# Will this change to a Trainium2 kernel pass its check?

The kernel runs 3 model parts in a row (swinl, fnetl, tinyllama) on the 8 cores of one Trainium2 chip. It is written with Tile and Bass and kept as a source tree under src/, which a build step joins into one file. The check builds it, runs it in the instruction-level simulator with the race detector on, and compares the outputs with a reference. The source before the change passes.

## The change

~~~diff
--- a/src/fnetl/tokens.py
+++ b/src/fnetl/tokens.py
@@ -28,33 +28,42 @@
     for h in range(8):
         inst = nc.tensor.matmul(k.arena.bank(bank)[:, :128], lhsT=window(k, h), rhs=t["red2"][:, a, 128 * h : 128 * h + 128], start=False, stop=h == 7, skip_group_check=True)
     k.at[f"v_{name}"] = k.pe.mark(inst)
-def normalize(k, name, a, bank, i, out):
+def normalize(k, *tiles):
     nc, t = k.nc, k.t
-    v, stat = k.arena.bank(bank)[:, :128], k.arena.bank(bank)[:, 128:130]
-    st, mv = t["st3"][:, a, :], t["mv3"][:, a, :]
-    k.dve.wait(k.at[f"v_{name}"], k.at["gains"])
-    k.dve.then(nc.vector.bn_stats(out=st, in_=v))
-    k.dve.then(nc.vector.bn_aggr(out=mv[:, 0:2], in_=st))
-    m = k.dve.mark(nc.vector.scalar_tensor_tensor(out=mv[:, 1:2], in0=mv[:, 0:1], scalar=mv[:, 0:1], in1=mv[:, 1:2], op0=OP.mult, op1=OP.add))
-    k.pe.wait(m)
-    m = k.pe.mark(nc.tensor.matmul(stat, lhsT=t["mean8"][:], rhs=mv[:, 0:2], start=False, stop=True, skip_group_check=True))
-    k.dve.wait(m)
-    k.dve.then(nc.vector.tensor_copy(mv[:, 2:4], stat))
-    m = k.dve.mark(nc.vector.scalar_tensor_tensor(out=mv[:, 4:5], in0=mv[:, 2:3], scalar=mv[:, 2:3], in1=mv[:, 3:4], op0=OP.mult, op1=OP.subtract, reverse1=True))
-    rstd = norm.rsqrt(k, mv[:, 5:6], mv[:, 4:5], m)
-    m = k.dve.mark(nc.vector.scalar_tensor_tensor(out=t["t1"][:, a, :], in0=v, scalar=mv[:, 2:3], in1=t["gains"][:, i, :], op0=OP.subtract, op1=OP.mult))
-    k.give([m], bank)
-    k.dve.wait(m, rstd)
-    return k.dve.mark(nc.vector.scalar_tensor_tensor(out=out, in0=t["t1"][:, a, :], scalar=mv[:, 5:6], in1=t["gains"][:, i + 1, :], op0=OP.mult, op1=OP.add))
-def first(k, a, bank):
-    k.at[f"x1hi{a}"] = normalize(k, f"yf{a}", a, bank, 0, k.t["x1hi"][:, a, :])
+    v = {a: k.arena.bank(bank) for _, a, bank, _, _ in tiles}
+    mv = {a: t["mv3"][:, a, :] for a in v}
+    ready, rstd, done = {}, {}, []
+    for name, a, *_ in tiles:
+        k.dve.wait(k.at[f"v_{name}"], k.at["gains"])
+        k.dve.then(nc.vector.bn_stats(out=t["st3"][:, a, :], in_=v[a][:, :128]))
+        k.dve.then(nc.vector.bn_aggr(out=mv[a][:, 0:2], in_=t["st3"][:, a, :]))
+        ready[a] = k.dve.mark(nc.vector.scalar_tensor_tensor(out=mv[a][:, 1:2], in0=mv[a][:, 0:1], scalar=mv[a][:, 0:1], in1=mv[a][:, 1:2], op0=OP.mult, op1=OP.add))
+    for a in v:
+        k.pe.wait(ready[a])
+        ready[a] = k.pe.mark(nc.tensor.matmul(v[a][:, 128:130], lhsT=t["mean8"][:], rhs=mv[a][:, 0:2], start=False, stop=True, skip_group_check=True))
+    for a in v:
+        k.dve.wait(ready[a])
+        k.dve.then(nc.vector.tensor_copy(mv[a][:, 2:4], v[a][:, 128:130]))
+        m = k.dve.mark(nc.vector.scalar_tensor_tensor(out=mv[a][:, 4:5], in0=mv[a][:, 2:3], scalar=mv[a][:, 2:3], in1=mv[a][:, 3:4], op0=OP.mult, op1=OP.subtract, reverse1=True))
+        rstd[a] = norm.rsqrt(k, mv[a][:, 5:6], mv[a][:, 4:5], m)
+    for _, a, bank, i, _ in tiles:
+        m = k.dve.mark(nc.vector.scalar_tensor_tensor(out=t["t1"][:, a, :], in0=v[a][:, :128], scalar=mv[a][:, 2:3], in1=t["gains"][:, i, :], op0=OP.subtract, op1=OP.mult))
+        k.give([m], bank)
+    for _, a, _, i, out in tiles:
+        k.dve.wait(m, rstd[a])
+        done.append(k.dve.mark(nc.vector.scalar_tensor_tensor(out=out, in0=t["t1"][:, a, :], scalar=mv[a][:, 5:6], in1=t["gains"][:, i + 1, :], op0=OP.mult, op1=OP.add)))
+    return done
+def first(k, blocks, banks):
+    done = normalize(k, *((f"yf{a}", a, bank, 0, k.t["x1hi"][:, a, :]) for a, bank in zip(blocks, banks)))
+    k.at.update({f"x1hi{a}": m for a, m in zip(blocks, done)})
+def second(k, blocks, banks):
+    done = normalize(k, *((f"red2_{a}", a, bank, 2, k.t["y1o"][:, a, :]) for a, bank in zip(blocks, banks)))
+    k.at.update({f"y1o{a}": m for a, m in zip(blocks, done)})
 def low_part(k, a):
     nc, t = k.nc, k.t
     m = k.dve.mark(nc.vector.scalar_tensor_tensor(out=t["x1f"][:, a, :], in0=t["t1"][:, a, :], scalar=t["mv3"][:, a, 5:6], in1=t["gains"][:, 1, :], op0=OP.mult, op1=OP.add))
     k.dve.wait(m, k.at[f"x1hi{a}"])
     k.at[f"x1lo{a}"] = k.dve.mark(nc.vector.tensor_tensor(out=t["x1lo"][:, a, :], in0=t["x1f"][:, a, :], in1=t["x1hi"][:, a, :], op=OP.subtract))
-def second(k, a, bank):
-    k.at[f"y1o{a}"] = normalize(k, f"red2_{a}", a, bank, 2, k.t["y1o"][:, a, :])
 def send_transposed(k, name, src, a, ready, bank, lane):
     nc, t = k.nc, k.t
     k.take(bank)
--- a/src/schedule.py
+++ b/src/schedule.py
@@ -97,77 +97,85 @@
     fourier.begin(k)
     mlp.up(k, "d", (4, 5, 6))
 def fnetl(k):
-    t = k.t
+    t, both = k.t, (k.dve, k.act)
     for i in range(3):
         fourier.add(k, i)
+    warm(k, 2, 0, hot(k))
     fourier.send_rows(k)
     k.stream.until("w_up30", *(k.at[f"redc{i}_sent"] for i in range(3)))
     fourier.positions(k, 2, 1, 7, k.dve)
-    fourier.channels(k, 2, 0, (k.dve, k.act))
+    warm(k, 1, 0, hot(k))
+    fourier.channels(k, 2, 0, both)
     fourier.send(k, 2)
-    ln_mid.send(k, "e", k.at["h2dg"])
-    fourier.positions(k, 0, 2, 2, k.act)
-    fourier.channels(k, 0, 4, (k.act, k.act))
-    fourier.channels(k, 1, 0, (k.act, k.act))
+    fourier.positions(k, 0, 2, 2, k.dve)
     tokens.begin_first(k, 2, 6)
+    for a in range(2):
+        fourier.channels(k, a, (4, 0)[a], both)
+        fourier.send(k, a)
     tokens.add(k, "yf2", 2, 6)
-    tokens.first(k, 2, 6)
+    tokens.first(k, (2,), (6,))
     k.stream.until("w_gate1", k.at["yf2_sent"])
     tokens.send_transposed(k, "xT2", t["x1hi"][:, 2, :], 2, k.at["x1hi2"], 7, k.dve)
-    for a in range(2):
-        fourier.send(k, a)
-    k.stream.until("w_up31", k.at["xT2_sent"])
+    mlp.critical_rows(k, 4)
     tokens.low_part(k, 2)
-    mlp.critical_rows(k, 2)
-    mlp.down(k, "d", (4, 0), (k.act, k.act))
-    fnetl_mlp.up(k, 2, 3, (3, 7, 2, 6))
-    fnetl_mlp.down(k, 2, 2, 4, (k.dve, k.act))
-    fnetl_mlp.send(k, 2)
-    k.stream.until("w_up32", k.at["red2_2_sent"])
     for a in range(2):
         tokens.begin_first(k, a, 2 + a)
+    mlp.down(k, "d", 0, 0, (k.act, k.act))
+    for a in range(2):
         tokens.add(k, f"yf{a}", a, 2 + a)
-        tokens.first(k, a, 2 + a)
-        tokens.send_transposed(k, f"xT{a}", t["x1hi"][:, a, :], a, k.at[f"x1hi{a}"], 7, k.dve)
+    tokens.first(k, (0, 1), (2, 3))
+    mlp.down(k, "d", 1, 4, (k.act, k.act))
+    k.stream.until("w_up31", k.at["xT2_sent"])
+    for a in range(2):
+        tokens.send_transposed(k, f"xT{a}", t["x1hi"][:, a, :], a, k.at[f"x1hi{a}"], (7, 6)[a], k.dve)
         tokens.low_part(k, a)
-    mlp.up(k, "e", (4, 5, 0))
+    fnetl_mlp.up(k, 2, 3, (2, 3, 0, 1))
+    fnetl_mlp.down(k, 2, 2, 4, both)
+    fnetl_mlp.send(k, 2)
+    k.stream.until("w_gate2", k.at["red2_2_sent"])
     tokens.begin_second(k, 2, 6)
+    fnetl_mlp.up(k, 0, 2, (2, 3))
     tokens.add(k, "red2_2", 2, 6)
-    tokens.second(k, 2, 6)
+    tokens.second(k, (2,), (6,))
     tokens.send_transposed(k, "z", t["y1o"][:, 2, :], 2, k.at["y1o2"], 7, k.dve)
     inputs.scale(k, 6)
-    tokens.send_rows(k, 2)
+    mlp.down(k, "d", 2, 0, (k.act, k.act))
     for i in range(3):
         mlp.send(k, "d", i)
-    k.stream.until("w_up33", k.at["z_sent"])
-    mlp.down(k, "e", (4, 0), (k.act, k.act))
-    for i in range(2):
-        mlp.send(k, "e", i)
-    k.pool.wait(k.at["v_yf1"], k.at["y0c1"])
-    down.pad(k)
+    for a in range(2):
+        fnetl_mlp.down(k, a, 0, (4, 2)[a], (k.act, k.act))
+        fnetl_mlp.send(k, a)
 def tinyllama(k):
     inputs.transposed(k)
-    fnetl_mlp.up(k, 0, 2, (2, 3))
+    ln_mid.send(k, "e", k.at["z"])
+    tokens.send_rows(k, 2)
+    k.stream.until("w_up33", k.at["z_sent"])
+    gate_up.matmuls(k, range(8))
+    mlp.up(k, "e", (6, 7, 2))
+    gate_up.matmuls(k, range(8, 12))
+    for i in range(2):
+        mlp.down(k, "e", i, (6, 2)[i], (k.act, k.act))
+        mlp.send(k, "e", i)
+    k.stream.until("w_dn3_3", *(k.at[f"rede{i}_sent"] for i in range(2)))
+    mlp.finish(k, "d", 6, ((32, 64), (64, 80)), k.at["y0c0"], k.at["y0c1"])
     for a in range(2):
-        fnetl_mlp.down(k, a, 0, (6, 2)[a], (k.act, k.act))
-        fnetl_mlp.send(k, a)
-    k.stream.until("w_dn3_3", *(k.at[f"rede{i}_sent"] for i in range(2)))
-    gate_up.matmuls(k, 0, {})
+        tokens.begin_second(k, a, 2 + a)
+        tokens.add(k, f"red2_{a}", a, 2 + a)
+    tokens.second(k, (0, 1), (2, 3))
+    gate_up.matmuls(k, range(12, 16), (0,))
     gate_up.silu(k, 0)
-    mlp.finish(k, "d", 2, ((32, 64), (64, 80)), k.at["y0c0"], k.at["y0c1"])
-    mlp.send_rows(k, "y0ng", 32, k.at["y0d1"])
-    gate_up.matmuls(k, 1, {3: lambda: mlp.finish(k, "e", 2, ((0, 32),)), 6: lambda: gate_up.transpose(k, 0)})
-    mlp.send_last_rows(k, k.at["y0e1"])
+    for a in range(2):
+        tokens.send_rows(k, a)
+    mlp.finish(k, "e", 6, ((0, 32),))
+    mlp.send_rows(k, k.at["y0d1"], k.at["y0e1"])
+    k.pool.wait(k.at["y0c1"])
+    down.pad(k)
+    gate_up.matmuls(k, range(12, 16), (1,))
     gate_up.silu(k, 1)
+    gate_up.transpose(k, 0)
     down.first_half(k)
-    for a in range(2):
-        tokens.begin_second(k, a, 4 + a)
-        tokens.add(k, f"red2_{a}", a, 4 + a)
     gate_up.transpose(k, 1)
     down.second_half(k)
-    for a in range(2):
-        tokens.second(k, a, 4 + a)
-        tokens.send_rows(k, a)
     k.rank_act = k.nc.scalar.partition_id()
     down.finish(k)
 
--- a/src/stores.py
+++ b/src/stores.py
@@ -1,5 +1,5 @@
 ARRIVALS = {
-    "y0g": ("y0ng", "y0ng_own", "y0e"),
+    "y0g": ("y0ng", "y0ng_own"),
     "y1g": ("y1g0", "y1g1", "y1g2"),
     **{f"y2g{n}": (f"y2_{n}",) for n in range(4)},
 }
--- a/src/swinl/mlp.py
+++ b/src/swinl/mlp.py
@@ -28,21 +28,19 @@
     src = out.rearrange("p (r a b) -> p r a b", a=blocks, b=16)
     k.at[f"hid{batch}{m}"] = k.act.mark(k.nc.scalar.activation(dst, src, ACT.Gelu_apprx_tanh, bias=col(k, "b_up", m)))
     k.give([k.at[f"hid{batch}{m}"]], bank)
-def down(k, batch, banks, lanes):
+def down(k, batch, i, b0, lanes):
     nc, t = k.nc, k.t
     k.pe.wait(k.at["w_dn1"], *(k.at[f"hid{batch}{m}"] for m in range(HIDDEN_TILES)))
-    lo, hi = BATCHES[batch]
-    for i in range(hi - lo):
-        done, b0 = [], banks[i % len(banks)]
-        k.take(b0, b0 + 1)
-        for n, lane in enumerate(lanes):
-            out = k.arena.bank(b0 + n)[:, :384]
-            for m in range(HIDDEN_TILES):
-                inst = nc.tensor.matmul(out, lhsT=t["hid" + batch][:, m, i, :], rhs=t["w_dn1"][:, m, 384 * n : 384 * n + 384], start=m == 0, stop=m == 2)
-            lane.wait(k.pe.mark(inst))
-            done.append(copy(k, lane, t["part" + batch][:, i, 384 * n : 384 * n + 384], out))
-            k.give([done[n]], b0 + n)
-        k.at[f"part{batch}{i}"] = done
+    k.take(b0, b0 + 1)
+    done = []
+    for n, lane in enumerate(lanes):
+        out = k.arena.bank(b0 + n)[:, :384]
+        for m in range(HIDDEN_TILES):
+            inst = nc.tensor.matmul(out, lhsT=t["hid" + batch][:, m, i, :], rhs=t["w_dn1"][:, m, 384 * n : 384 * n + 384], start=m == 0, stop=m == 2)
+        lane.wait(k.pe.mark(inst))
+        done.append(copy(k, lane, t["part" + batch][:, i, 384 * n : 384 * n + 384], out))
+        k.give([done[n]], b0 + n)
+    k.at[f"part{batch}{i}"] = done
 def down_channels(k, banks):
     nc, t = k.nc, k.t
     k.pe.wait(k.at["w_dn1"], *(k.at[f"hidc{m}"] for m in range(HIDDEN_TILES)))
@@ -92,8 +90,6 @@
         k.act.wait(k.pe.mark(inst))
         k.at[f"y0c{n}"] = copy(k, k.act, t["y0"][64:128, 384 * n : 384 * n + 384], out[64:128, :])
         k.give([k.at[f"y0c{n}"]], b0 + n)
-def send_rows(k, name, lo, *after):
-    to_rank0(k, name, lambda r: [(k.t["y0g"][lo:128, r, :], k.t["y0"][lo:128, :])], *after)
-def send_last_rows(k, *after):
-    k.exchange.send("y0e", k.t["y0g"][:32], k.t["y0"][:32, :], *after, repeat="R p c -> S p R c")
+def send_rows(k, *after):
+    to_rank0(k, "y0ng", lambda r: [(k.t["y0g"][:, r, :], k.t["y0"][:])], *after)
 
--- a/src/tinyllama/gate_up.py
+++ b/src/tinyllama/gate_up.py
@@ -2,17 +2,20 @@
 from src.tinyllama.config import CHUNKS
 from src.tinyllama.inputs import ORDER
 BANKS = ((0, 1), (4, 5))
-def matmuls(k, c, between):
+def matmuls(k, tiles, chunks=(0, 1)):
     nc, t = k.nc, k.t
-    lo, hi = CHUNKS[c]
-    k.take(*BANKS[c])
-    for i, kt in enumerate(ORDER):
+    for c in chunks:
+        if tiles[0] == 0:
+            k.take(*BANKS[c])
+    for i in tiles:
+        kt = ORDER[i]
         k.pe.wait(k.at[f"hT3_{kt}"], k.at[f"w_gate{kt // 4}"], k.at[f"w_up3{kt // 4}"])
-        for b, w in zip(BANKS[c], ("w_gate", "w_up3")):
-            inst = nc.tensor.matmul(k.arena.bank(b)[:, : hi - lo], lhsT=t["hT3"][:, kt, :], rhs=t[w][:, kt, lo:hi], start=i == 0, stop=i == 15)
-        if i in between:
-            between[i]()
-    k.at[f"gu{c}"] = k.pe.mark(inst)
+        for c in chunks:
+            lo, hi = CHUNKS[c]
+            for b, w in zip(BANKS[c], ("w_gate", "w_up3")):
+                inst = nc.tensor.matmul(k.arena.bank(b)[:, : hi - lo], lhsT=t["hT3"][:, kt, :], rhs=t[w][:, kt, lo:hi], start=i == 0, stop=i == 15)
+            if i == 15:
+                k.at[f"gu{c}"] = k.pe.mark(inst)
 def silu(k, c):
     nc, t = k.nc, k.t
     lo, hi = CHUNKS[c]
~~~

## Review

The diff rewrites matmuls in src/tinyllama/gate_up.py so that four banks stay taken from the first tile on and silu follows a split accumulation. This read asks what silu and transpose wait on, which banks transpose takes, and which marks they set.

~~~text
$ cat -n src/tinyllama/gate_up.py | sed -n '1,60p'
1	from src.common.types import ACT, BF16, OP
2	from src.tinyllama.config import CHUNKS
3	from src.tinyllama.inputs import ORDER
4	BANKS = ((0, 1), (4, 5))
5	def matmuls(k, c, between):
6	    nc, t = k.nc, k.t
7	    lo, hi = CHUNKS[c]
8	    k.take(*BANKS[c])
9	    for i, kt in enumerate(ORDER):
10	        k.pe.wait(k.at[f"hT3_{kt}"], k.at[f"w_gate{kt // 4}"], k.at[f"w_up3{kt // 4}"])
11	        for b, w in zip(BANKS[c], ("w_gate", "w_up3")):
12	            inst = nc.tensor.matmul(k.arena.bank(b)[:, : hi - lo], lhsT=t["hT3"][:, kt, :], rhs=t[w][:, kt, lo:hi], start=i == 0, stop=i == 15)
13	        if i in between:
14	            between[i]()
15	    k.at[f"gu{c}"] = k.pe.mark(inst)
16	def silu(k, c):
17	    nc, t = k.nc, k.t
18	    lo, hi = CHUNKS[c]
19	    g, u = (k.arena.bank(b)[:, : hi - lo] for b in BANKS[c])
20	    th, gated = t["th"][:, lo:hi], t["gated"][:, : hi - lo]
21	    k.act.wait(k.at[f"gu{c}"], k.at["rms"])
22	    k.dve.wait(k.act.mark(nc.scalar.activation(th, g, ACT.Tanh, scale=t["rms"][:, 0:1])), k.at["rms"])
23	    k.dve.then(nc.vector.scalar_tensor_tensor(out=gated, in0=th, scalar=1.0, in1=g, op0=OP.add, op1=OP.mult))
24	    k.at[f"hid3_{c}"] = k.dve.mark(nc.vector.scalar_tensor_tensor(out=t["hid3"][:, lo:hi], in0=u, scalar=t["rms"][:, 1:2], in1=gated, op0=OP.mult, op1=OP.mult))
25	    k.give([k.at[f"hid3_{c}"]], *BANKS[c])
26	def transpose(k, c):
27	    nc, t = k.nc, k.t
28	    lo, hi = CHUNKS[c]
29	    b = 2 + c
30	    k.take(b)
31	    k.pe.wait(k.at[f"hid3_{c}"])
32	    pt = k.arena.bank(b, dtype=BF16)[:, :384].rearrange("p (k c) -> p k c", c=128)
33	    for j in range(3):
34	        at = lo + 128 * j
35	        w = min(128, hi - at)
36	        inst = nc.tensor.transpose(pt[:w, j, :], t["hid3"][:, at : at + w], t["ident"][:])
37	    k.act.wait(k.pe.mark(inst))
38	    if c == 0:
39	        done = k.act.mark(nc.scalar.copy(t["hidT3"][:, :3, :], pt))
40	    else:
41	        nc.scalar.copy(t["hidT3"][:, 3:5, :], pt[:, :2, :])
42	        done = k.act.mark(nc.scalar.copy(t["hidT3"][:64, 5, :], pt[:64, 2, :]))
43	    k.at[f"hidT3_{c}"] = done
44	    k.give([done], b)
~~~

silu reads banks 0,1 or 4,5 after gu{c} and transpose takes bank 2 or 3; gated starts at column 0 for both chunks. The diff's first lines call mark, then, take and give; where are they defined? This read of src/common/lanes.py asks what each of those in that file orders.

~~~text
$ cat -n src/common/lanes.py | sed -n '1,70p'
1	class Lane:
2	    def __init__(self, tc, engine, name):
3	        self.e, self.sem, self.n, self.seen = engine, tc.alloc_semaphore(f"{name}_lane"), 0, {}
4	    def mark(self, inst):
5	        inst.then_inc(self.sem, 1)
6	        self.n += 1
7	        return self.sem, self.n
8	    def wait(self, *marks):
9	        for m in marks:
10	            if isinstance(m, list):
11	                self.wait(*m)
12	                continue
13	            sem, n = m
14	            if self.seen.get(sem.num, 0) < n:
15	                self.e.wait_ge(sem, n)
16	                self.seen[sem.num] = n
17	    def then(self, inst):
18	        m = self.mark(inst)
19	        self.wait(m)
20	        return m
21	def copy(k, lane, dst, src):
22	    return lane.mark(k.nc.scalar.copy(dst, src) if lane is k.act else k.nc.vector.tensor_copy(dst, src))
~~~

lanes.py lines 4 to 20 show per-engine counters that only rise, a wait skipped when an equal or higher count was already awaited, and then as mark plus wait on the same engine. The diff changes lifetimes of th, gated, hid3, t1, st3 and mv3. This read of plan.py in src/tinyllama, next to gate_up.py, asks where that package places its tiles, if the file does so.

~~~text
$ cat -n src/tinyllama/plan.py | sed -n '1,60p'
1	from src.common.types import BF16, F32
2	PLAN = [
3	    ("w_gate", "w_l3", 0, [128, 16, 704], BF16),
4	    ("w_up3", "w_l3", 22528, [128, 16, 704], BF16),
5	    ("w_dn3", "w_l3", 45056, [128, 6, 2048], BF16),
6	    ("g_rows", "const", 7168, [16, 128], BF16),
7	    ("g_col", "const", 7424, [128, 16], F32),
8	    ("ms", "const", 7488, [128, 8], F32),
9	    ("rms_own", "w_dft", 32320, [128, 2], F32),
10	    ("rms", "w_dft", 32352, [128, 2], F32),
11	    ("square", "w_dft", 32384, [128, 128], BF16),
12	    ("hT3", "w_dft", 0, [128, 16, 128], BF16),
13	    ("th", "w_dft", 4096, [128, 704], F32),
14	    ("hid3", "w_dft", 6912, [128, 704], BF16),
15	    ("red3", "w_in", 0, [96, 2048], BF16),
16	    ("hidT3", "w_in", 4608, [128, 6, 128], BF16),
17	    ("part3", "w_in", 6912, [128, 2048], BF16),
18	    ("y2", "w_in", 21248, [128, 512], BF16),
19	    ("gated", "w_in", 22272, [128, 384], F32),
20	    *((f"y2g{n}", "x2", 7680 + 1024 * n, [128, 512], BF16) for n in range(4)),
21	]
~~~

plan.py answers: gated lies in w_in 22272 to 23808 (384 columns of 4 bytes from line 19), th in w_dft 4096 to 6912 and hid3 at 6912 to 8320. Which other tiles in src/ are placed in w_in, w_dft, x2 or const?

~~~text
$ grep -rnE '"(w_in|w_dft|x2|const)", ' src
src/swinl/plan.py:3:    ("w_q", "w_in", 0, [128, 6, 384], BF16),
src/swinl/plan.py:4:    ("w_k", "w_in", 4608, [128, 6, 384], BF16),
src/swinl/plan.py:5:    ("w_v", "w_in", 9216, [128, 6, 384], BF16),
src/swinl/plan.py:6:    ("vtab", "w_in", 13824, [128, 3, 480], BF16),
src/swinl/plan.py:10:    ("colb", "const", 1152, [128, 48], BF16),
src/swinl/plan.py:11:    ("rows", "const", 1248, [6, 128], BF16),
src/swinl/plan.py:12:    ("cols", "const", 1504, [128, 60], F32),
src/swinl/plan.py:13:    ("b_o", "const", 1760, [1, 768], BF16),
src/swinl/plan.py:14:    ("b_dn1", "const", 3296, [1, 768], BF16),
src/swinl/plan.py:15:    ("st1", "const", 4832, [128, 2, 12], F32),
src/swinl/plan.py:16:    ("mv1", "const", 4928, [128, 2, 4], F32),
src/swinl/plan.py:17:    ("mx", "const", 4960, [128, 6, 4], F32),
src/swinl/plan.py:18:    ("rs", "const", 5056, [128, 3, 8], F32),
src/swinl/plan.py:19:    ("st2", "const", 5152, [128, 12], F32),
src/swinl/plan.py:20:    ("mv2", "const", 5216, [128, 4], F32),
src/swinl/plan.py:21:    ("xw", "w_in", 16704, [128, 2, 768], BF16),
src/swinl/plan.py:22:    ("p", "w_in", 19776, [128, 2, 4, 256], BF16),
src/swinl/plan.py:34:    ("x1", "x2", 0, [128, 768], F32),
src/swinl/plan.py:35:    ("xn2", "x2", 3072, [128, 768], BF16),
src/swinl/plan.py:36:    ("y0", "x2", 4608, [128, 768], BF16),
src/swinl/plan.py:37:    ("h2c", "x2", 6144, [128, 6, 48], BF16),
src/swinl/plan.py:38:    ("h2d", "x2", 6720, [128, 6, 48], BF16),
src/swinl/plan.py:39:    ("h2e", "x2", 7296, [128, 6, 32], BF16),
src/swinl/plan.py:47:    ("h2dg", "w_in", 0, [128, 8, 6, 48], BF16),
src/swinl/plan.py:48:    ("hidd", "w_in", 4608, [128, 3, 3, 128], BF16),
src/swinl/plan.py:49:    ("partd", "w_in", 6912, [128, 3, 768], BF16),
src/swinl/plan.py:50:    ("redd", "w_in", 11520, [128, 3, 768], BF16),
src/swinl/plan.py:51:    ("rede", "w_in", 16128, [128, 2, 768], BF16),
src/common/consts.py:3:    ("ident", "const", 0, [128, 128], BF16),
src/common/consts.py:4:    ("wsel", "const", 256, [128, 256], BF16),
src/common/consts.py:5:    ("wsel12", "const", 7520, [96, 32], BF16),
src/common/consts.py:6:    ("flip", "const", 768, [128, 32], BF16),
src/common/consts.py:7:    ("ones", "const", 832, [1, 128], BF16),
src/common/consts.py:8:    ("neg_half", "const", 1088, [128, 2], F32),
src/common/consts.py:9:    ("tiny", "const", 1120, [128, 8], F32),
src/common/consts.py:10:    ("ones_f", "const", 6112, [1, 128], F32),
src/common/consts.py:11:    ("eps_row", "const", 6624, [1, 4], F32),
src/common/consts.py:12:    ("mean8", "const", 6656, [128, 128], F32),
src/common/consts.py:13:    ("mod16", "x2", 16896, [16, 128], BF16),
src/common/consts.py:14:    ("own_x", "const", 5600, [128, 2, 128], BF16),
(75 lines in all)
~~~

The printed part of the list (40 of 75 lines) puts p at w_in 19776 to 23872 over gated's bytes, and hidd, partd, redd and rede below 19200; the lines of other packages were not shown. Which tiles does src/fnetl place, and where, so that new neighbours of gated, th and hid3 appear?

~~~text
$ grep -rnE '^ +\*?\(*f?"[a-zA-Z0-9_{}]+", "[a-z0-9_]+", |^ALIAS|^REGIONS|pool\(|CHUNKS =' src/fnetl
src/fnetl/plan.py:3:    ("cs", "w_dft", 0, [128, 2, 1024], BF16),
src/fnetl/plan.py:4:    ("tT", "w_dft", 4096, [128, 3, 2, 384], BF16),
src/fnetl/plan.py:5:    ("t_rows", "w_dft", 8704, [128, 2, 3, 384], BF16),
src/fnetl/plan.py:6:    ("rows2", "w_l3", 33280, [1, 4, 1024], BF16),
src/fnetl/plan.py:7:    ("w_up2", "w_mlp2", 0, [128, 8, 512], BF16),
src/fnetl/plan.py:8:    ("w_dn2", "w_mlp2", 8192, [128, 4, 1024], BF16),
src/fnetl/plan.py:9:    ("gains", "x2", 13824, [128, 4, 128], BF16),
src/fnetl/plan.py:10:    ("b_dn2", "x2", 14848, [1, 1024], BF16),
src/fnetl/plan.py:11:    ("wone", "x2", 17152, [1, 256], BF16),
src/fnetl/plan.py:12:    ("b_up2b", "const", 5280, [128, 4], BF16),
src/fnetl/plan.py:13:    ("b_up2", "const", 5312, [128, 4], F32),
src/fnetl/plan.py:14:    ("x1o", "w_dft", 30528, [128, 3, 96], BF16),
src/fnetl/plan.py:15:    ("xs", "w_dft", 29184, [128, 3, 128], BF16),
src/fnetl/plan.py:16:    ("pq", "w_dft", 27648, [128, 2, 384], BF16),
src/fnetl/plan.py:17:    ("xrow", "x2", 7680, [16, 3, 8, 128], BF16),
src/fnetl/plan.py:18:    ("part2", "w_o", 0, [128, 3, 1024], BF16),
src/fnetl/plan.py:19:    ("red2", "w_dft", 13312, [128, 3, 1024], BF16),
src/fnetl/plan.py:20:    ("x1hi", "w_o", 6144, [128, 3, 128], BF16),
src/fnetl/plan.py:21:    ("x1lo", "w_o", 6912, [128, 3, 128], BF16),
src/fnetl/plan.py:22:    ("y1o", "w_o", 7680, [128, 3, 128], BF16),
src/fnetl/plan.py:23:    ("st3", "w_dft", 32128, [128, 3, 6], F32),
src/fnetl/plan.py:24:    ("mv3", "w_dft", 32224, [128, 3, 8], F32),
src/fnetl/plan.py:25:    ("x1f", "w_in", 19200, [128, 3, 128], F32),
src/fnetl/plan.py:26:    ("hid2", "w_dft", 8704, [128, 4, 3, 128], BF16),
src/fnetl/plan.py:27:    ("t1", "w_dft", 11776, [128, 3, 128], F32),
src/fnetl/plan.py:28:    ("xTo", "w_dft", 31104, [128, 3, 128], BF16),
src/fnetl/plan.py:29:    ("xT", "w_dft", 19456, [128, 3, 8, 128], BF16),
src/fnetl/plan.py:30:    ("y1g", "out", 12288, [128, 3, 1024], BF16),
~~~

No fnetl tile printed lies over gated; x1f in w_in ends at 20736. Hazard: gated is written by silu(1) while silu(0)'s last DVE instruction may still read it, since transpose(0), whose line 31 wait on hid3_0 preceded gu1, now follows silu(1). Others: banks, rsqrt scratch, t_rows under t1. What do the docs say of two instructions on one engine?

~~~text
$ grep -rnE 'same engine|same-engine|program order|race detect|write-after-read|WAR\b|overlap.*engine|pipelin' docs
(library or docs, not printed)
~~~

The grep shows, among others, lines 325 and 354 of 02-vector-engine.md: line 325 tells of stale reads in two cases measured on trn2, in the default relaxed ordering mode, between consecutive DVE ops without a semaphore, and line 354 says that the race detector reports a case named hang, judged on addresses once resolved. What exact condition decides it for the gated pair?

~~~text
$ cat -n docs/trainium-docs/engines/02-vector-engine.md | sed -n '318,372p'
(library or docs, not printed)
~~~

The hang rule needs a first instruction whose two tensor inputs from SBUF begin in unlike quadrants, which the printed gated instructions do not have; the read-after-write warning does not say whether a write after a read needs a wait. From the schedule hunk, mlp.finish for e runs between silu(0) and silu(1). Does finish, in swinl/mlp.py, make Vector wait for anything later than hid3_0?

~~~text
$ cat -n src/swinl/mlp.py | sed -n '46,100p'
46	def down_channels(k, banks):
47	    nc, t = k.nc, k.t
48	    k.pe.wait(k.at["w_dn1"], *(k.at[f"hidc{m}"] for m in range(HIDDEN_TILES)))
49	    done = []
50	    for j in range(6):
51	        b = banks[j % len(banks)]
52	        k.take(b)
53	        out = k.arena.bank(b)[:, :384]
54	        for m in range(HIDDEN_TILES):
55	            inst = nc.tensor.matmul(out, lhsT=t["w_dn1"][:, m, 128 * j : 128 * j + 128], rhs=t["hidc"][:, m].rearrange("p a r -> p (a r)"), start=m == 0, stop=m == 2)
56	        lane = (k.dve, k.act)[j % 2]
57	        lane.wait(k.pe.mark(inst))
58	        done.append(copy(k, lane, t["partc"][:, j, :], out))
59	        k.give(done[-1:], b)
60	        if j % 2:
61	            dst, src = (t[name][:, j - 1 : j + 1, :].rearrange("p k r -> p (k r)") for name in ("redc", "partc"))
62	            k.exchange.send(f"redc{j // 2}", dst, src, done[-2:], rearrange="R (S b) f -> S (R b) f")
63	def send(k, batch, i, *after):
64	    dst, src = (k.t[name + batch][:, i, :] for name in ("red", "part"))
65	    k.exchange.send(f"red{batch}{i}", dst, src, k.at[f"part{batch}{i}"], *after, rearrange="R (S b) f -> S (R b) f")
66	def finish(k, batch, b0, rows, *after):
67	    nc, t = k.nc, k.t
68	    lo, hi = BATCHES[batch]
69	    k.take(b0, b0 + 1)
70	    for n in range(2):
71	        c, out = slice(384 * n, 384 * n + 384), k.arena.bank(b0 + n)[:, :384]
72	        nc.tensor.matmul(out, lhsT=t["ones"][:], rhs=t["b_dn1"][:, c], start=True, stop=False)
73	        for g in range(lo, hi):
74	            k.pe.wait(k.at[f"red{batch}{g - lo}"])
75	            at = 128 - 16 * g
76	            inst = nc.tensor.matmul(out, lhsT=t["wsel"][:, at : at + 128], rhs=t["red" + batch][:, g - lo, c], start=False, stop=g == hi - 1)
77	        k.dve.wait(k.pe.mark(inst), k.at["x1s1"], *after)
78	        for r0, r1 in rows:
79	            done = k.dve.mark(nc.vector.tensor_tensor(out=t["y0"][r0:r1, c], in0=out[r0:r1, :], in1=t["x1"][r0:r1, c], op=OP.add))
80	        k.give([done], b0 + n)
81	        k.at[f"y0{batch}{n}"] = done
82	def critical_rows(k, b0):
83	    nc, t = k.nc, k.t
84	    k.take(b0, b0 + 1)
85	    k.pe.wait(k.at["xrow"], k.at["consts"])
86	    for n in range(2):
87	        out = k.arena.bank(b0 + n)[:, :384]
88	        for a in range(3):
89	            at = 128 - 16 * (5 + a)
90	            x = t["xrow"][:, a].rearrange("b r (j c) -> b j r c", c=16)[:, 3 * n : 3 * n + 3]
91	            inst = nc.tensor.matmul(out, lhsT=t["wsel"][:16, at : at + 128], rhs=x, start=a == 0, stop=a == 2)
92	        k.act.wait(k.pe.mark(inst))
93	        k.at[f"y0c{n}"] = copy(k, k.act, t["y0"][64:128, 384 * n : 384 * n + 384], out[64:128, :])
94	        k.give([k.at[f"y0c{n}"]], b0 + n)
95	def send_rows(k, name, lo, *after):
96	    to_rank0(k, name, lambda r: [(k.t["y0g"][lo:128, r, :], k.t["y0"][lo:128, :])], *after)
97	def send_last_rows(k, *after):
98	    k.exchange.send("y0e", k.t["y0g"][:32], k.t["y0"][:32, :], *after, repeat="R p c -> S p R c")
~~~

No: lines 66 to 81 make Vector wait on Tensor, x1s1 and the extra marks, none of them hid3_0, and its two adds carry marks without waits. So whether gated is safe turns on how the race detector judges two accesses of one engine. Which library lines state that rule?

~~~text
$ grep -rnE '(same|one|own|single|in.order).{0,40}(engine|queue).{0,80}(race|order|overwrit|read)|race.{0,80}(same|in.order).{0,30}engine|WAR |write.after.read' lib/concourse
(library or docs, not printed)
~~~

Those lines, in tile_autobufs.py, collective.py, integration.py and two_stream_order.py, do not show the detector's rule. The gated hazard still turns on it. Which library lines name the race detector together with reads, writes, engines or semaphores?

~~~text
$ grep -rnE '([Rr]ace.?[Dd]etector|race_detect).{0,160}(order|engine|read|write|overlap|wait|retire|complet)' lib/concourse
(library or docs, not printed)
~~~

The list points to race_detector.py line 24 and to bass_interp.py, but shows no rule for one engine. In race_detector.py, which lines say how a later write of the same engine is judged against an earlier read, which is the gated case?

~~~text
$ grep -rnE 'same.engine|in.order|program.order|pipelin|WAR|[Ww]rite.after|own engine|engine'"'"'s|earlier read|later write|clock' lib/concourse/race_detector.py
(library or docs, not printed)
~~~

That file holds no such rule; line 24 names race_detector.rs, so the treatment of one engine stays unread. The gated case still needs a complete list from src/: who awaits hid3_ marks, which lines touch gated, which Vector then steps exist, and where rsqrt, take and give are defined?

~~~text
$ grep -rnE 'hid3_|gated|dve\.then\(|def (rsqrt|take|give|until|warm)\b|rsqrt\(|dve\.wait\(k\.dve|dve\.wait\(m' src
src/swinl/mix.py:9:    k.dve.then(nc.vector.reciprocal(rs, pm[:, :, :, 32]))
src/swinl/ln_in.py:12:    k.dve.then(nc.vector.tensor_copy(cols[:, 48:54], pc))
src/common/norm.py:9:    k.dve.wait(m)
src/common/norm.py:10:    k.dve.then(nc.vector.bn_aggr(out=mv[:, 0:2], in_=st))
src/common/norm.py:12:    return rsqrt(k, mv[:, 1:2], mv[:, 1:2], m)
src/common/norm.py:13:def rsqrt(k, out, x, *after):
src/common/warm.py:1:def warm(k, n, bank, data, width=512):
src/common/stream.py:18:    def until(self, last, *after):
src/common/kernel.py:19:    def take(self, *banks):
src/common/kernel.py:22:    def give(self, marks, *banks):
src/tinyllama/inputs.py:34:    k.dve.wait(m)
src/tinyllama/inputs.py:37:    r = norm.rsqrt(k, ms[:, 2:3], ms[:, 1:2], m)
src/tinyllama/inputs.py:39:    k.dve.then(nc.vector.tensor_scalar_mul(own[:, 0:1], ms[:, 2:3], 0.5))
src/tinyllama/plan.py:19:    ("gated", "w_in", 22272, [128, 384], F32),
src/tinyllama/gate_up.py:20:    th, gated = t["th"][:, lo:hi], t["gated"][:, : hi - lo]
src/tinyllama/gate_up.py:23:    k.dve.then(nc.vector.scalar_tensor_tensor(out=gated, in0=th, scalar=1.0, in1=g, op0=OP.add, op1=OP.mult))
src/tinyllama/gate_up.py:24:    k.at[f"hid3_{c}"] = k.dve.mark(nc.vector.scalar_tensor_tensor(out=t["hid3"][:, lo:hi], in0=u, scalar=t["rms"][:, 1:2], in1=gated, op0=OP.mult, op1=OP.mult))
src/tinyllama/gate_up.py:25:    k.give([k.at[f"hid3_{c}"]], *BANKS[c])
src/tinyllama/gate_up.py:31:    k.pe.wait(k.at[f"hid3_{c}"])
src/fnetl/tokens.py:36:    k.dve.then(nc.vector.bn_stats(out=st, in_=v))
src/fnetl/tokens.py:37:    k.dve.then(nc.vector.bn_aggr(out=mv[:, 0:2], in_=st))
src/fnetl/tokens.py:41:    k.dve.wait(m)
src/fnetl/tokens.py:42:    k.dve.then(nc.vector.tensor_copy(mv[:, 2:4], stat))
src/fnetl/tokens.py:44:    rstd = norm.rsqrt(k, mv[:, 5:6], mv[:, 4:5], m)
src/fnetl/tokens.py:47:    k.dve.wait(m, rstd)
src/fnetl/tokens.py:54:    k.dve.wait(m, k.at[f"x1hi{a}"])
src/fnetl/fourier.py:27:        k.dve.wait(m)
~~~

Only gate_up.py lines 20 to 24 use gated, line 31 waits on hid3_ by name and line 25 also gives it to the banks; rsqrt, take and give are defined in common/norm.py and kernel.py, whose bodies were not read. Does the check report the rewrite of gated by silu(1) against the read of silu(0)?

## Verdict

1. The change splits gate_up.matmuls, runs silu(0) before the last chunk-1 tiles, and moves transpose(0) behind silu(1).
2. Both chunks use gated from column 0: gate_up.py line 20 slices from column 0, and plan.py line 19 places one tile at w_in 22272. The Vector instruction of line 24 reads it; line 23 for chunk 1 overwrites it.
3. Before, transpose(0) ran inside chunk 1's matmuls. With its line 31, Tensor had awaited at least hid3_0's count, there or earlier (lanes.py line 14 skips a wait already covered), before gu1; Scalar waits for gu1 on line 21 and Vector for Scalar on line 22. That chain ordered the overwrite after the read.
4. Now silu(1) precedes transpose(0). Line 24 only marks, and lanes.py lines 4 to 20 add a wait only through wait or then. Between the two, finish for e (mlp.py lines 66 to 81) names no wait on hid3_0 and takes banks 6,7, whereas hid3_0 is given to banks 0,1. Only issue order on Vector remains.
5. This risk weighs most. The detector's rule for a write after a read on one engine was not read; likely it demands a semaphore, so a data race is reported.
6. th is sliced by lo:hi, so its chunks are separate; y0ng waits on y0d1 and y0e1. Still open: take and give, stream order, rsqrt scratch, t_rows (8704 to 13312) under t1 (11776 to 13312), and the y0g arrivals; weighed as less likely to fail.

Forecast: data race.

## The check

~~~text
tile_stack_swinl_fnetl_tinyllama.py: 37 modules, 1507 lines
E   concourse.bass_interp.WorkerRaceCondition: Worker process crashed during simulation: 1 (exit code 1), 2 (exit code 1), 3 (exit code 1), 4 (exit code 1), 7 (exit code 1), 8 (exit code 1)
E   Worker 1 raised bass_rust.RaceCondition: Single-core race (core 0)
E   WRITE(timed_kernel/gated_201) without proper synchronization with prior op READ(timed_kernel/gated_201) which is DVE instruction #144, but this WRITE is only synchronized with DVE instructions through #143.
E   Prior Instruction I-1993 : DVE TensorScalarPtr wait:S[dve_lane]>=142 out=[dt.bfloat16@timed_kernel/hid3_196_set:[[704, 128], [1, 384]]] in=[dt.float32@arena_psum_set+512:[[4096, 128], [1, 384]], dt.float32@timed_kernel/rms_192_set+1:[[2, 128], [1, 1]], dt.float32@timed_kernel/gated_201_set:[[384, 128], [1, 384]]] op0=AluOpType.mult reverse0=False op1=AluOpType.mult reverse1=False apply_transpose=False is_tensor_scalar_addr=False is_scalar_tensor_tensor=True is_tensor_tensor_scan=False negate_second_output=False  update:S[dve_lane]++1 layer=timed_kernel
E   Current Instruction I-3757 : DVE TensorScalarPtr wait:S[act_lane]>=93 out=[dt.float32@timed_kernel/gated_201_set:[[384, 128], [1, 320]]] in=[dt.float32@timed_kernel/th_195_set+384:[[704, 128], [1, 320]], 1, dt.float32@arena_psum_set+2048:[[4096, 128], [1, 320]]] op0=AluOpType.add reverse0=False op1=AluOpType.mult reverse1=False apply_transpose=False is_tensor_scalar_addr=False is_scalar_tensor_tensor=True is_tensor_tensor_scan=False negate_second_output=False  update:S[dve_lane]++1 layer=timed_kernel
E   Prior READ AP: PhysicalAccessPattern(ap=[[384, 128], [1, 384]], offset=0, dtype=dt.float32, dynamic_ap_info=None, memref='timed_kernel/gated_201', memsetref='timed_kernel/gated_201_set', shape_register=None, bass_ap=None)
E   Current WRITE AP: PhysicalAccessPattern(ap=[[384, 128], [1, 320]], offset=0, dtype=dt.float32, dynamic_ap_info=None, memref='timed_kernel/gated_201', memsetref='timed_kernel/gated_201_set', shape_register=None, bass_ap=None)
E   Shadow view of prior READ:1596
E   Shadow view of current WRITE:1653
E   Prior Instruction Traceback:
E     File "test_sim_stack_swinl_fnetl_tinyllama.py", line 1161, in test_tile_stack_swinl_fnetl_tinyllama
E       _rtest()
E     File "test_sim_stack_swinl_fnetl_tinyllama.py", line 867, in test_tile_stack_swinl_fnetl_tinyllama
E       _ret = tile_stack_swinl_fnetl_tinyllama_kernel(tc, ins, outs)
E     File "src/main.py:6, in tile_stack_swinl_fnetl_tinyllama_kernel
E       schedule__run(tc, ins, outs)
E     File "src/schedule.py:28, in schedule__run
E       schedule__tinyllama(k)
E     File "src/schedule.py:166, in schedule__tinyllama
E       tinyllama_gate_up__silu(k, 0)
E     File "src/tinyllama/gate_up.py:27, in tinyllama_gate_up__silu
E       k.at[f"hid3_{c}"] = k.dve.mark(nc.vector.scalar_tensor_tensor(out=t["hid3"][:, lo:hi], in0=u, scalar=t["rms"][:, 1:2], in1=gated, op0=common_types__OP.mult, op1=common_types__OP.mult))
E   Current Instruction Traceback:
E     File "test_sim_stack_swinl_fnetl_tinyllama.py", line 1161, in test_tile_stack_swinl_fnetl_tinyllama
E       _rtest()
E     File "test_sim_stack_swinl_fnetl_tinyllama.py", line 867, in test_tile_stack_swinl_fnetl_tinyllama
E       _ret = tile_stack_swinl_fnetl_tinyllama_kernel(tc, ins, outs)
E     File "src/main.py:6, in tile_stack_swinl_fnetl_tinyllama_kernel
E       schedule__run(tc, ins, outs)
E     File "src/schedule.py:28, in schedule__run
E       schedule__tinyllama(k)
E     File "src/schedule.py:174, in schedule__tinyllama
E       tinyllama_gate_up__silu(k, 1)
E     File "src/tinyllama/gate_up.py:26, in tinyllama_gate_up__silu
E       k.dve.then(nc.vector.scalar_tensor_tensor(out=gated, in0=th, scalar=1.0, in1=g, op0=common_types__OP.add, op1=common_types__OP.mult))
E   caused by RuntimeError: in instruction I-3757: OpDebugInfo(OpDebugInfoData { op_name: None, tensorizer_id: None, filename: Some("tile_stack_swinl_fnetl_tinyllama.py"), lineno: Some(1237), bass_funcname: Some("tinyllama_gate_up__silu"), kernel_name: Some("test_tile_stack_swinl_fnetl_tinyllama:timed_kernel"), 
E   (The other workers' errors are in this exception's `raised`, and on stderr.)
1 failed
~~~

## Finding the cause

Yes: worker 1 reports the gated write, I-3757 of silu(1), ordered only through Vector instruction 143, against the read of instruction 144, I-1993. Do the other workers in check.log name gated too, or a second tile?

~~~text
$ grep -rnE 'raised |without proper synchronization|RaceCondition|deadlock|SemaphoreRace' check.log
34:bass_rust.RaceCondition: Single-core race (core 0)
94:bass_rust.RaceCondition: Single-core race (core 1)
154:bass_rust.RaceCondition: Single-core race (core 6)
214:bass_rust.RaceCondition: Single-core race (core 7)
274:bass_rust.RaceCondition: Single-core race (core 2)
334:bass_rust.RaceCondition: Single-core race (core 3)
390:E   concourse.bass_interp.WorkerRaceCondition: Worker process crashed during simulation: 1 (exit code 1), 2 (exit code 1), 3 (exit code 1), 4 (exit code 1), 7 (exit code 1), 8 (exit code 1)
391:E   Worker 1 raised bass_rust.RaceCondition: Single-core race (core 0)
392:E   WRITE(timed_kernel/gated_201) without proper synchronization with prior op READ(timed_kernel/gated_201) which is DVE instruction #144, but this WRITE is only synchronized with DVE instructions through #143.
~~~

Six cores raise RaceCondition; the printed matches give the pair on gated for worker 1 alone, and they name no second tile. Lines 16 to 31 were read before the change; the traceback puts silu three lines lower. Do the lines of the changed silu still read as they did, for a wait to be placed before the write?

~~~text
$ cat -n src/tinyllama/gate_up.py | sed -n '1,36p'
1	from src.common.types import ACT, BF16, OP
2	from src.tinyllama.config import CHUNKS
3	from src.tinyllama.inputs import ORDER
4	BANKS = ((0, 1), (4, 5))
5	def matmuls(k, tiles, chunks=(0, 1)):
6	    nc, t = k.nc, k.t
7	    for c in chunks:
8	        if tiles[0] == 0:
9	            k.take(*BANKS[c])
10	    for i in tiles:
11	        kt = ORDER[i]
12	        k.pe.wait(k.at[f"hT3_{kt}"], k.at[f"w_gate{kt // 4}"], k.at[f"w_up3{kt // 4}"])
13	        for c in chunks:
14	            lo, hi = CHUNKS[c]
15	            for b, w in zip(BANKS[c], ("w_gate", "w_up3")):
16	                inst = nc.tensor.matmul(k.arena.bank(b)[:, : hi - lo], lhsT=t["hT3"][:, kt, :], rhs=t[w][:, kt, lo:hi], start=i == 0, stop=i == 15)
17	            if i == 15:
18	                k.at[f"gu{c}"] = k.pe.mark(inst)
19	def silu(k, c):
20	    nc, t = k.nc, k.t
21	    lo, hi = CHUNKS[c]
22	    g, u = (k.arena.bank(b)[:, : hi - lo] for b in BANKS[c])
23	    th, gated = t["th"][:, lo:hi], t["gated"][:, : hi - lo]
24	    k.act.wait(k.at[f"gu{c}"], k.at["rms"])
25	    k.dve.wait(k.act.mark(nc.scalar.activation(th, g, ACT.Tanh, scale=t["rms"][:, 0:1])), k.at["rms"])
26	    k.dve.then(nc.vector.scalar_tensor_tensor(out=gated, in0=th, scalar=1.0, in1=g, op0=OP.add, op1=OP.mult))
27	    k.at[f"hid3_{c}"] = k.dve.mark(nc.vector.scalar_tensor_tensor(out=t["hid3"][:, lo:hi], in0=u, scalar=t["rms"][:, 1:2], in1=gated, op0=OP.mult, op1=OP.mult))
28	    k.give([k.at[f"hid3_{c}"]], *BANKS[c])
29	def transpose(k, c):
30	    nc, t = k.nc, k.t
31	    lo, hi = CHUNKS[c]
32	    b = 2 + c
33	    k.take(b)
34	    k.pe.wait(k.at[f"hid3_{c}"])
35	    pt = k.arena.bank(b, dtype=BF16)[:, :384].rearrange("p (k c) -> p k c", c=128)
36	    for j in range(3):
~~~

Yes: lines 25 to 27 of the changed gate_up.py read as before. Does the run pass when silu for chunk 1 makes Vector wait for hid3_0 before line 26 overwrites gated, or does the check then report something else?

The check names a write of gated (I-3757, gate_up.py line 26 in silu(1)) against the read by Vector instruction 144 (I-1993, line 27 in silu(0)); the write is ordered only through instruction 143. Line 23 begins gated at column 0 for both chunks, so the bytes overlap. Line 27 only marks hid3_0, and no later Vector wait reaches that count before line 26 runs again. Before the change, transpose(0) ran within chunk 1's matmuls; by then Tensor had awaited at least hid3_0's count, there or earlier, ahead of gu1, which Scalar and then Vector awaited. The hunk in src/schedule.py that puts gate_up.transpose(k, 0) after gate_up.silu(k, 1) removed that chain. The detector does not accept issue order on one engine for this pair.

~~~diff
--- a/src/tinyllama/gate_up.py
+++ b/src/tinyllama/gate_up.py
@@ -23,6 +23,8 @@
     th, gated = t["th"][:, lo:hi], t["gated"][:, : hi - lo]
     k.act.wait(k.at[f"gu{c}"], k.at["rms"])
     k.dve.wait(k.act.mark(nc.scalar.activation(th, g, ACT.Tanh, scale=t["rms"][:, 0:1])), k.at["rms"])
+    if c == 1:
+        k.dve.wait(k.at["hid3_0"])
     k.dve.then(nc.vector.scalar_tensor_tensor(out=gated, in0=th, scalar=1.0, in1=g, op0=OP.add, op1=OP.mult))
     k.at[f"hid3_{c}"] = k.dve.mark(nc.vector.scalar_tensor_tensor(out=t["hid3"][:, lo:hi], in0=u, scalar=t["rms"][:, 1:2], in1=gated, op0=OP.mult, op1=OP.mult))
     k.give([k.at[f"hid3_{c}"]], *BANKS[c])
~~~

The race on gated should disappear, because Vector waits for the hid3_0 count before silu(1) writes. The wait is on an earlier Vector instruction. The kernel likely passes; a fault in the parts that were not read, such as bank order or arrivals, could still show.

~~~text
tile_stack_swinl_fnetl_tinyllama.py: 37 modules, 1509 lines
Relative error of output 0 in the simulator: 4.290e-03
Relative error of output 1 in the simulator: 5.456e-03
Relative error of output 2 in the simulator: 6.911e-03
1 passed
~~~

## Why

In src/tinyllama/gate_up.py both chunks of silu start the tile gated at column 0. The Vector instruction that computes hid3_0 reads it, and silu(1) overwrites it on the same engine. Before the change, Tensor had awaited hid3_0 by transpose(0), ahead of gu1; Scalar waited for gu1, and Vector for Scalar. In the new src/schedule.py transpose(0) follows silu(1), and the check raised RaceCondition: the write was synchronized with Vector instructions through 143, while the read was 144. One added Vector wait on hid3_0 ahead of the write, with nothing else altered, made the kernel pass, which bears out the missing order.

In these versions the reuse of gated held where a chain through Tensor and Scalar, or a direct Vector wait, covered hid3_0, and failed where issue order on Vector alone remained.

Read before the verdict: src/tinyllama/gate_up.py:1-60, src/common/lanes.py:1-70, src/tinyllama/plan.py:1-60, docs/trainium-docs/engines/02-vector-engine.md:318-372, src/swinl/mlp.py:46-100.
